# Will this change to a Trainium2 kernel pass its check?

The kernel runs 3 model parts in a row (opt, t5dec, granited) on the 8 cores of one Trainium2 chip. It is written with Tile and Bass and kept as a source tree under src/, which a build step joins into one file. The check builds it, runs it in the instruction-level simulator with the race detector on, and compares the outputs with a reference. The source before the change passes.

## The change

~~~diff
--- a/src/common/heads.py
+++ b/src/common/heads.py
@@ -5,7 +5,7 @@
 HEAD = 64
 HEADS = 4
 SCALE = 0.125
-WEIGHED, DIVIDED = 1.6, 1.0
+WEIGHED, DIVIDED = 2.4, 1.6
 BANK = 512
 def _scores(kit, place, q, k, rows, pair, width, causal_at):
     nc, views = kit.nc, []
@@ -35,7 +35,7 @@
     yield from kit.claim("turn" + small)
     turned = yield from turn_columns(kit, prob[:], blocks, "turn" + small)
     kit.release("prob" + small)
-    yield Wait(0.8 + width / 1000)
+    yield Wait(1.4 + width / 1000)
     for b in range(blocks):
         ends = dict(start=b == 0, stop=b == blocks - 1)
         at = head * HEAD
--- a/src/common/matmul.py
+++ b/src/common/matmul.py
@@ -7,15 +7,6 @@
     last = len(pairs) - 1
     for i, (lhs, rhs) in enumerate(pairs):
         kit.nc.tensor.matmul(view, lhsT=lhs, rhs=rhs, start=opens and i == 0, stop=closes and i == last, skip_group_check=True)
-def chain(kit, view, pairs, opens=True):
-    size = 1
-    for n in view.shape[1:]:
-        size *= n
-    step = max(1, round(QUANTUM / (size * COLUMN)))
-    for at in range(0, len(pairs), step):
-        end = min(at + step, len(pairs))
-        chain_now(kit, view, pairs[at:end], opens and at == 0, end == len(pairs))
-        yield Pe((end - at) * size * COLUMN)
 def project(kit, every, outs, phase=None, order=range(BLOCKS), first=True, last=True):
     width = sum(view.shape[1] for view, _, _ in outs)
     step = max(1, round(QUANTUM / (width * COLUMN)))
@@ -32,12 +23,17 @@
         yield Pe((end - at) * width * COLUMN)
 def partial_rows(kit, lhs, weights):
     part = kit.tile([P, WIDTH], BF16, "part")
-    for n in range(0, WIDTH, WIDE):
-        yield from kit.claim("acc")
-        acc = kit.arena.acc([P, WIDE])
-        yield from chain(kit, acc[:], [(lhs(k), w[:, n : n + WIDE]) for k, w in enumerate(weights)])
-        kit.copy(part[:, n : n + WIDE], acc[:])
-        kit.release("acc")
+    for n in range(0, WIDTH, 2 * WIDE):
+        yield from kit.claim("acc", 2)
+        accs = [(kit.arena.acc([P, WIDE]), slice(n + i * WIDE, n + (i + 1) * WIDE)) for i in range(2)]
+        for k, w in enumerate(weights):
+            for acc, at in accs:
+                kit.nc.tensor.matmul(acc[:], lhsT=lhs(k), rhs=w[:, at], start=k == 0, stop=k == len(weights) - 1)
+            if k % 4 == 3 or k == len(weights) - 1:
+                yield Pe((k % 4 + 1) * 2 * WIDE * COLUMN)
+        for acc, at in accs:
+            kit.copy(part[:, at], acc[:])
+        kit.release("acc", 2)
     return part
 def turn_columns(kit, rows, count, tag):
     out = kit.tile([P, count, P], BF16, tag)
--- a/src/opt/attention.py
+++ b/src/opt/attention.py
@@ -29,7 +29,7 @@
     nc.vector.tensor_tensor(state.k[:, :, at], turn[:, 2:4, :], bias(1), ALU.add)
     state.keyed += 1
     yield Pe(4 * TURN)
-    yield Wait(1.4)
+    yield Wait(2.0)
     return q
 def attention(kit, state, stream, layer, chunk, every):
     q = yield from projections(kit, state, stream, layer, chunk, every)
--- a/src/schedule.py
+++ b/src/schedule.py
@@ -54,7 +54,7 @@
         weave.add(memory.prepare(kit, second.memory, stream), 2.5)
         weave.add(t5.take(kit, second, given), -2)
         weave.add(run_ahead(kit, second, stream, given), -2)
-        weave.add(t5.decoder(kit, second, stream, given, outs[1]), 30)
+        weave.add(t5.decoder(kit, second, stream, given, outs[1]), -3)
         for i in range(GRANITE_LAYERS):
             weave.add(turn_keys(kit, stream, i, third), 20 + i)
         weave.add(more_slots(stream, given), -4)
--- a/src/t5dec/attention.py
+++ b/src/t5dec/attention.py
@@ -28,7 +28,7 @@
     yield Wait(0.8)
     turned = yield from turn_columns(kit, rows[:], 4, "rows")
     yield Wait(0.8)
-    mixed = yield from attend(kit, 30, turned[:, 0:2, :], turned[:, 2:4, :], lambda b: values[:], P, 0)
+    mixed = yield from attend(kit, -3, turned[:, 0:2, :], turned[:, 2:4, :], lambda b: values[:], P, 0)
     return (yield from _output(kit, stream, "o", mixed))
 def cross_attention(kit, stream, every, memory):
     yield from stream.need(("t5", "cq"), ("t5", "co"))
@@ -43,6 +43,6 @@
     yield Wait(0.7)
     turned = yield from turn_columns(kit, rows[:], 2, "q")
     yield Wait(0.6)
-    mixed = yield from attend(kit, 30, turned[:], memory.keys[:], lambda b: memory.values[:, b, :], MEMORY)
+    mixed = yield from attend(kit, -3, turned[:], memory.keys[:], lambda b: memory.values[:, b, :], MEMORY)
     return (yield from _output(kit, stream, "co", mixed))
 
~~~

## Review

The diff removes chain from matmul.py, claims two acc slots at once in partial_rows and moves the T5 decoder to priority -3. Which files does src/ hold, so that the arena, claim and weave code can be found?

~~~text
$ wc -l src/*
    1 src/NAME
  206 src/build.py
   63 src/common/arena.py
   56 src/common/consts.py
   41 src/common/exchange.py
   71 src/common/few.py
   31 src/common/gates.py
   61 src/common/heads.py
   56 src/common/kit.py
   17 src/common/layout.py
   54 src/common/matmul.py
   12 src/common/names.py
   79 src/common/own.py
   32 src/common/softmax.py
  105 src/common/stream.py
   63 src/common/weave.py
  106 src/granited/attention.py
   16 src/granited/cache.py
   12 src/granited/config.py
   28 src/granited/mlp.py
   26 src/granited/plan.py
   39 src/granited/stages.py
   76 src/granited/state.py
   11 src/main.py
   41 src/opt/attention.py
   21 src/opt/config.py
   43 src/opt/mlp.py
   17 src/opt/plan.py
   34 src/opt/stages.py
   47 src/opt/state.py
   63 src/schedule.py
   47 src/t5dec/attention.py
   13 src/t5dec/config.py
  141 src/t5dec/first.py
   56 src/t5dec/memory.py
   42 src/t5dec/mlp.py
   24 src/t5dec/plan.py
   72 src/t5dec/stages.py
 1923 total
~~~

The listing gave 38 files. How do kit.claim and kit.release count slots and who wakes a waiting claim?

~~~text
$ cat -n src/common/kit.py | sed -n '1,56p'
1	from concourse import mybir
2	from src.common.arena import ACC, ATT, PLAN, Arena
3	from src.common.consts import Consts
4	from src.common.names import ACT, P
5	from src.common.weave import Until, Weave
6	class Kit:
7	    def __init__(self, tc, stack):
8	        self.tc, self.nc = tc, tc.nc
9	        self.weave = Weave()
10	        self.nc.scalar.preload_act_table_set("natural_log_exp_and_others")
11	        self.arena = Arena(tc, stack)
12	        self.const = Consts(self.nc, self.arena.const)
13	        self.exchange = self.stream = None
14	        self.pending = []
15	        self.busy = {"act": 0.0, "dve": 0.0}
16	        self.left = {"acc": ACC[1], "att": ATT[1]} | {tag: PLAN[tag][2] for tag in ("hid", "hidT", "prob", "prob_small", "turn", "turn_small")}
17	    def tile(self, shape, dtype, tag):
18	        return self.arena.tile(shape, dtype, tag)
19	    def after(self, later, earlier):
20	        how = mybir.DependencyInfo(mybir.DependencyClass.Sync, mybir.DependencyReason.DATA)
21	        self.tc.add_manual_dep(later.ins, earlier.ins.name, how, reason="queue policy")
22	    def phase(self, ins, us):
23	        self.stream.window(us, ins)
24	        if self.pending:
25	            self.pending.pop(0)(ins)
26	    def flush(self, ins):
27	        while self.pending:
28	            self.pending.pop(0)(ins)
29	    def claim(self, tag, count=1):
30	        if self.left[tag] < count:
31	            yield Until(lambda: self.left[tag] >= count)
32	        self.left[tag] -= count
33	    def release(self, tag, count=1):
34	        self.left[tag] += count
35	    def spend(self, name, size):
36	        self.busy[name] += 0.19 + size / 1200 if name == "act" else 0.08 + size / 960
37	    def pick(self, size):
38	        cost = {"act": 0.19 + size / 1200, "dve": 0.08 + size / 960}
39	        name = min(cost, key=lambda e: self.busy[e] + cost[e])
40	        self.busy[name] += cost[name]
41	        return name
42	    def copy(self, out, in_):
43	        size = 1
44	        for n in in_.shape[1:]:
45	            size *= n
46	        if self.pick(size) == "act":
47	            return self.nc.scalar.activation(out, in_, ACT.Copy)
48	        return self.nc.vector.tensor_copy(out, in_)
49	    def warm(self, us):
50	        bank = self.arena.att([P, 4, P])
51	        spread = self.const.ident[:].unsqueeze(1).to_broadcast([P, 4, P])
52	        for _ in range(round(us / 0.42)):
53	            self.nc.tensor.matmul(bank[:], lhsT=self.const.ident[:], rhs=spread, start=True, stop=True)
54	    def transpose(self, out, in_):
55	        rows = in_.shape[0]
56	        return self.nc.tensor.transpose(out, in_, self.const.ident[0:rows, 0:rows])
~~~

A claim waits at build time until enough slots of its tag are left. How many acc and att banks exist, and how many buffers has the part tag?

~~~text
$ cat -n src/common/arena.py | sed -n '1,63p'
1	from src.common.names import BF16, F32, P
2	KB = 1024
3	SLOT = 8 * KB
4	SLOTS = 13
5	PLAN = {}
6	_at = 0
7	def _place(**tags):
8	    global _at
9	    for tag, (size, bufs) in tags.items():
10	        PLAN[tag] = (_at, size, bufs)
11	        _at += size * bufs
12	def _share(tag, over, size, bufs, skip=0):
13	    PLAN[tag] = (PLAN[over][0] + skip, size, bufs)
14	_place(**{f"w{i}": (SLOT, 1) for i in range(SLOTS)})
15	_place(every=(4 * KB, 3), recv=(4 * KB, 3), every32=(KB, 1), recv32=(KB, 1))
16	_place(part=(4 * KB, 2))
17	_place(opt_early=(2 * KB, 1), opt_late=(4 * KB, 1), opt_up_bias=(2 * KB, 1))
18	_place(opt_k=(1536, 1), opt_v=(1536, 1), x=(KB, 4))
19	_place(prob=(2 * KB, 2), turn=(2 * KB, 2), mem_keys=(4 * KB, 1), mem_values=(4 * KB, 1))
20	_place(hid=(2 * KB, 2), hidT=(2 * KB, 2), rows=(KB, 2), q=(512, 3), mixed=(512, 2), t5_vectors=(1536, 1))
21	_share("prob_small", "prob", 768, 5)
22	_share("turn_small", "turn", 768, 5)
23	_share("raw_late", "mem_keys", 4 * KB, 1)
24	_share("raw_early", "mem_values", 2 * KB, 1)
25	_place(row32=(KB, 6))
26	_share("mem_turned", "row32", 4 * KB, 1)
27	_share("raw_granite", "row32", 3 * KB, 1)
28	_share("raw_t5", "row32", 1536, 1, 3 * KB)
29	_share("x_raw", "row32", 1536, 1, 4 * KB + 512)
30	_share("gate", "opt_k", 1280, 5)
31	_place(x_late=(KB, 2), own32=(512, 8), mid=(KB, 2), half=(512, 6), col=(64, 24))
32	_late = iter(range(SLOTS, SLOTS + 7))
33	def _slots(*places):
34	    out = []
35	    for over, skip in places:
36	        out.append(next(_late))
37	        _share(f"w{out[-1]}", over, SLOT, 1, skip)
38	    return out
39	AFTER_OPT = _slots(("every", 4 * KB), ("recv", 4 * KB), ("opt_early", 0))
40	AFTER_CROSS = _slots(("prob", 0), ("mem_keys", 0))
41	AFTER_T5 = _slots(("hid", 0))
42	TOTAL = _at
43	BANK = 2 * KB
44	ACC, FEW, ATT, TURNS = (0, 3), (3, 1), (4, 2), (6, 2)
45	class Arena:
46	    def __init__(self, tc, stack):
47	        self.const = stack.enter_context(tc.sbuf_pool(name="const", bufs=1))
48	        self.bytes = stack.enter_context(tc.sbuf_pool(name="arena", bufs=1))
49	        self.banks = stack.enter_context(tc.psum_pool(name="banks", bufs=1))
50	    def tile(self, shape, dtype, tag):
51	        at, size, bufs = PLAN[tag]
52	        return self.bytes.tile(shape, dtype, name=tag, tag=tag, bufs=bufs, offset=at)
53	    def _bank(self, name, place, shape, dtype):
54	        first, count = place
55	        return self.banks.tile(shape, dtype, name=name, tag=name, bufs=count, offset=first * BANK)
56	    def acc(self, shape, dtype=F32):
57	        return self._bank("acc", ACC, shape, dtype)
58	    def few(self, shape, dtype=F32):
59	        return self._bank("few", FEW, shape, dtype)
60	    def att(self, shape, dtype=F32):
61	        return self._bank("att", ATT, shape, dtype)
62	    def turn(self, shape, dtype=BF16):
63	        return self._bank("turn", TURNS, shape, dtype)
~~~

The number of slots is set in arena.py. How does the weave pick among streams by priority and treat an Until, a Wait and a Pe yield?

~~~text
$ cat -n src/common/weave.py | sed -n '1,63p'
1	COLUMN = 1 / 1950
2	TURN = 0.07
3	class Pe:
4	    def __init__(self, us):
5	        self.us = us
6	class Wait:
7	    def __init__(self, us):
8	        self.us = us
9	class At:
10	    def __init__(self, us):
11	        self.us = us
12	class Rank:
13	    def __init__(self, rank):
14	        self.rank = rank
15	class Until:
16	    def __init__(self, test):
17	        self.test = test
18	class Task:
19	    def __init__(self, stage, rank):
20	        self.stage, self.rank, self.ready, self.test = stage, rank, 0.0, None
21	class Weave:
22	    def __init__(self):
23	        self.now, self.tasks, self.idle = 0.0, [], 0.0
24	        self.marks, self.note = [], lambda: ""
25	        self.stuck = None
26	    def add(self, stage, rank):
27	        task = Task(stage, rank)
28	        task.ready = self.now
29	        self.tasks.append(task)
30	    def _next(self):
31	        free = [t for t in self.tasks if t.test is None or t.test()]
32	        if not free and self.stuck:
33	            self.stuck()
34	            free = [t for t in self.tasks if t.test is None or t.test()]
35	        assert free, "every stage waits for another"
36	        ready = [t for t in free if t.ready <= self.now]
37	        if ready:
38	            return min(ready, key=lambda t: t.rank)
39	        first = min(free, key=lambda t: (t.ready, t.rank))
40	        self.idle += first.ready - self.now
41	        self.now = first.ready
42	        return first
43	    def mark(self, what):
44	        self.marks.append(f"{what}@{self.now:.0f}{self.note()}")
45	    def run(self):
46	        while self.tasks:
47	            task = self._next()
48	            task.test = None
49	            try:
50	                said = next(task.stage)
51	            except StopIteration:
52	                self.tasks.remove(task)
53	                continue
54	            if isinstance(said, Pe):
55	                self.now += said.us
56	            elif isinstance(said, Wait):
57	                task.ready = self.now + said.us
58	            elif isinstance(said, At):
59	                task.ready = said.us
60	            elif isinstance(said, Rank):
61	                task.rank = said.rank
62	            else:
63	                task.test = said.test
~~~

The weave picks the ready task of lowest rank and emits in that order, and a rank of -3 beats -2. Which tasks run beside the decoder, and which guards order the slots that late weights share with other tags?

~~~text
$ cat -n src/schedule.py | sed -n '1,63p'
1	from src.common.arena import AFTER_OPT
2	from src.common.exchange import Exchange
3	from src.common.kit import Kit
4	from src.common.names import ENGINE
5	from src.common.stream import Stream
6	from src.common.weave import Until, Wait
7	from src.granited import plan as granite_plan
8	from src.granited import stages as granite
9	from src.granited.cache import turn_keys
10	from src.granited.config import LAYERS as GRANITE_LAYERS
11	from src.granited.state import GraniteState
12	from src.opt import plan as opt_plan
13	from src.opt import stages as opt
14	from src.opt.config import CHUNKS
15	from src.opt.state import OptState
16	from src.t5dec import memory
17	from src.t5dec import plan as t5_plan
18	from src.t5dec import stages as t5
19	from src.t5dec.first import run_ahead
20	def loads(ins):
21	    out = opt_plan.attention_loads(ins, 0) + t5_plan.memory_loads(ins) + opt_plan.mlp_loads(ins, 0)
22	    out += opt_plan.attention_loads(ins, 1) + opt_plan.mlp_loads(ins, 1)
23	    return out + t5_plan.loads(ins) + t5_plan.mlp_loads(ins) + granite_plan.loads(ins)
24	def later(act, when):
25	    yield Wait(when)
26	    act()
27	def share_few(second, third):
28	    third.finish()
29	    second.few = third.few
30	def more_slots(stream, given):
31	    yield Until(lambda: given.get("done") == CHUNKS)
32	    stream.give(AFTER_OPT)
33	def run(tc, stack, ins, outs):
34	    kit = Kit(tc, stack)
35	    stream = kit.stream = Stream(kit)
36	    stream.add(loads(ins))
37	    first = OptState(kit, ins)
38	    kit.exchange = Exchange(kit, stack, outs[0].shape[0] + outs[1].shape[0])
39	    small = kit.nc.gpsimd
40	    first.load_rest(kit.nc.scalar)
41	    second = t5.T5State(kit, ins, small)
42	    third = GraniteState(kit, ins, small)
43	    stream.pump()
44	    given = {}
45	    weave = kit.weave
46	    weave.note = lambda: f"/{stream.next}+{len(stream.free)}"
47	    weave.stuck = stream.force
48	    with tc.manual_schedule(engines={ENGINE.PE, ENGINE.Activation, ENGINE.DVE, ENGINE.SP}):
49	        first.begin()
50	        for finish, when in ((first.finish, 12.0), (second.finish, 25.0), (lambda: share_few(second, third), 30.0)):
51	            weave.add(later(finish, when), -3)
52	        for c in range(CHUNKS):
53	            weave.add(opt.chunk(kit, first, stream, c, outs[0], given), c)
54	        weave.add(memory.prepare(kit, second.memory, stream), 2.5)
55	        weave.add(t5.take(kit, second, given), -2)
56	        weave.add(run_ahead(kit, second, stream, given), -2)
57	        weave.add(t5.decoder(kit, second, stream, given, outs[1]), 30)
58	        for i in range(GRANITE_LAYERS):
59	            weave.add(turn_keys(kit, stream, i, third), 20 + i)
60	        weave.add(more_slots(stream, given), -4)
61	        weave.add(granite.decode(kit, third, stream, given, outs[2]), -2)
62	        weave.run()
63	    print(f"weave: {weave.now:.0f} us, PE idle {weave.idle:.0f}:", *weave.marks)
~~~

schedule.py gives AFTER_OPT once done equals CHUNKS. What does the rank passed to attend change in heads.py?

~~~text
$ cat -n src/common/heads.py | sed -n '1,61p'
1	from src.common.matmul import turn_columns
2	from src.common.names import BF16, P
3	from src.common.softmax import divide, weigh
4	from src.common.weave import COLUMN, Pe, Until, Wait
5	HEAD = 64
6	HEADS = 4
7	SCALE = 0.125
8	WEIGHED, DIVIDED = 1.6, 1.0
9	BANK = 512
10	def _scores(kit, place, q, k, rows, pair, width, causal_at):
11	    nc, views = kit.nc, []
12	    for at in range(0, width, BANK):
13	        n = min(BANK, width - at)
14	        s = getattr(kit.arena, place)([P, n])
15	        nc.tensor.matmul(s[:], lhsT=q[rows, pair, :], rhs=k[rows, pair, at : at + n], start=True, stop=causal_at is None)
16	        if causal_at is not None:
17	            nc.tensor.matmul(s[:, causal_at:n], lhsT=kit.const.ident[:], rhs=kit.const.causal[:], start=False, stop=True)
18	        views.append(s[:])
19	    return views
20	def _head(kit, head, q, k, values, mix, width, causal_at, finished, small):
21	    pair, hp = divmod(head, 2)
22	    rows = slice(hp * HEAD, (hp + 1) * HEAD)
23	    banks, blocks = -(-width // BANK), width // P
24	    place = "acc" if banks > 1 and hp else "att"
25	    yield from kit.claim("prob" + small)
26	    yield from kit.claim(place, banks)
27	    views = _scores(kit, place, q, k, rows, pair, width, causal_at)
28	    prob = kit.tile([P, width], BF16, "prob" + small)
29	    sums = weigh(kit, views, SCALE, prob[:])
30	    yield Pe((width + P) * COLUMN)
31	    yield Wait(WEIGHED + width / 450)
32	    kit.release(place, banks)
33	    divide(kit, prob[:], sums)
34	    yield Wait(DIVIDED + width / 2000)
35	    yield from kit.claim("turn" + small)
36	    turned = yield from turn_columns(kit, prob[:], blocks, "turn" + small)
37	    kit.release("prob" + small)
38	    yield Wait(0.8 + width / 1000)
39	    for b in range(blocks):
40	        ends = dict(start=b == 0, stop=b == blocks - 1)
41	        at = head * HEAD
42	        kit.nc.tensor.matmul(mix[rows, pair, :], lhsT=values(b)[:, at : at + HEAD], rhs=turned[:, b, :], **ends)
43	    kit.release("turn" + small)
44	    finished.append(head)
45	    yield Pe(width * COLUMN)
46	def attend(kit, rank, q, k, values, width, causal_at=None, bias=None, small=""):
47	    yield from kit.claim("acc")
48	    mix = kit.arena.acc([P, 2, P])
49	    finished = []
50	    for head in range(HEADS):
51	        kit.weave.add(_head(kit, head, q, k, values, mix, width, causal_at, finished, small), rank + head / 10)
52	    yield Until(lambda: len(finished) == HEADS)
53	    mixed = kit.tile([P, 2, P], BF16, "mixed")
54	    for pair in range(2):
55	        if bias is None:
56	            kit.copy(mixed[:, pair, :], mix[:, pair, :])
57	        else:
58	            kit.nc.vector.tensor_scalar_add(mixed[:, pair, :], mix[:, pair, :], bias[:, pair : pair + 1])
59	    kit.release("acc")
60	    yield Wait(1.3)
61	    return mixed
~~~

In schedule.py the decoder task moves from 30 to -3. Which guards does t5.decoder pass before it starts, and when does it give AFTER_CROSS and AFTER_T5?

~~~text
$ cat -n src/t5dec/stages.py | sed -n '1,72p'
1	from src.common import own
2	from src.common.arena import AFTER_CROSS, AFTER_T5
3	from src.common.consts import spread_vectors
4	from src.common.few import FEW
5	from src.common.layout import BLOCKS, FEATS, OWN, SEG
6	from src.common.names import BF16, F32, P
7	from src.common.weave import Until
8	from src.t5dec import attention
9	from src.t5dec.config import EPS, VECTORS
10	from src.t5dec.memory import Memory
11	from src.t5dec.mlp import mlp
12	CHAIN = 0
13	ROWS = 384
14	class T5State:
15	    def __init__(self, kit, ins, dma):
16	        self.kit = kit
17	        views = [ins[f"t5dec_{v}"].unsqueeze(0) for v in VECTORS]
18	        vectors, self.finish_vectors = spread_vectors(kit, views, "t5_vectors", "raw_t5", dma)
19	        self.raw = vectors.raw
20	        self.gain = lambda name: vectors.tile[:, VECTORS.index(name), :]
21	        self.memory = Memory(kit)
22	        self.few = self.first = None
23	        self.begun = False
24	    def finish(self):
25	        kit, n = self.kit, len(VECTORS)
26	        self.finish_vectors()
27	        turn = kit.arena.turn([P, n, 2, SEG])
28	        for i in range(n):
29	            for half in range(2):
30	                kit.transpose(turn[:, i, half, :], self.raw[:, i, half:FEATS:2])
31	        self.gains = kit.arena.const.tile([P, n, BLOCKS], BF16, name="t5_gains")
32	        kit.nc.vector.tensor_copy(self.gains[:], turn[:].rearrange("q n h g -> q n (h g)"))
33	        self.causal = kit.arena.const.tile([P, FEW], BF16, name="t5_causal")
34	        for head in range(P // FEW):
35	            kit.nc.vector.tensor_copy(self.causal[head * FEW : (head + 1) * FEW, :], kit.const.causal[0:FEW, 0:FEW])
36	    def turned_gain(self, name):
37	        return self.gains[:, VECTORS.index(name)]
38	def take(kit, state, before):
39	    yield Until(lambda: before.get(0) is not None)
40	    kit.stream.windows = True
41	    every = yield from own.share(kit, before[0], CHAIN)
42	    first = kit.tile([P, BLOCKS, FEW], BF16, "row32")
43	    given = every[:, 0 : FEW // OWN, :].rearrange("q r (t j) -> q j (r t)", j=BLOCKS)
44	    kit.nc.vector.tensor_copy(first[:], given)
45	    state.first = first[:]
46	def decoder(kit, state, stream, before, out):
47	    yield Until(lambda: state.begun)
48	    x = kit.tile([P, FEATS], F32, "x_late")
49	    kit.nc.vector.tensor_copy(x[:], before[0][:])
50	    sums = kit.tile([P, 2], F32, "col")
51	    h = yield from own.rms_norm(kit, x, sums, state.gain("g_a"), EPS, first=True)
52	    every = yield from own.share(kit, h, CHAIN)
53	    yield from stream.need(*(("t5", n) for n in "qkvo"))
54	    kit.weave.mark("self-all")
55	    part = yield from attention.self_attention(kit, stream, every)
56	    x, sums = yield from own.collect(kit, part, x, CHAIN, on_pe=True, tag="x_late")
57	    h = yield from own.rms_norm(kit, x, sums, state.gain("g_c"), EPS)
58	    every = yield from own.share(kit, h, CHAIN)
59	    kit.weave.mark("cross-all")
60	    part = yield from attention.cross_attention(kit, stream, every, state.memory)
61	    stream.give(AFTER_CROSS)
62	    x, sums = yield from own.collect(kit, part, x, CHAIN, on_pe=True, tag="x_late")
63	    h = yield from own.rms_norm(kit, x, sums, state.gain("g_m"), EPS)
64	    every = yield from own.share(kit, h, CHAIN)
65	    kit.weave.mark("mlp-all")
66	    part = yield from mlp(kit, stream, every)
67	    stream.give(AFTER_T5)
68	    x, _ = yield from own.collect(kit, part, x, CHAIN, on_pe=True, tag="x_late")
69	    y = kit.tile([P, FEATS], BF16, "half")
70	    kit.nc.vector.tensor_copy(y[:], x[:])
71	    kit.weave.mark("t5-done")
72	    own.publish(kit, y, out, ROWS)
~~~

Which tags, slots and banks does run_ahead in first.py hold, and does its use of att, prob and turn depend on the order against the decoder?

~~~text
$ cat -n src/t5dec/first.py | sed -n '75,141p'
75	        kit.transpose(turn[:, b, :], prob[:, b * P : (b + 1) * P])
76	    half = MEMORY // P // 2
77	    nc.vector.tensor_copy(turned[:, 0:half, :], turn[:, 0:half, :])
78	    nc.scalar.copy(turned[:, half:, :], turn[:, half:, :])
79	    mixed = _mix(kit, turned[:], lambda b: memory.values[:, b, :], P)
80	    w = stream.get("t5", "co")
81	    accs = output_blocks(kit, [w[:, 0, :], w[:, 1, :]], [mixed[:, 0, :], mixed[:, 1, :]])
82	    stream.done("t5", "co")
83	    return accs
84	def mlp(kit, state, stream, h, square):
85	    accs = []
86	    for n in ("gate", "up"):
87	        tiles = [stream.get("t5", n, i) for i in range(len(GATE_LOADS))]
88	        of = {j: (tiles[i], j % 8 - a) for i, (a, b) in enumerate(GATE_LOADS) for j in range(16) if a <= j % 8 < b}
89	        acc = (kit.arena.att if accs else kit.arena.few)([P, COLUMNS, FEW])
90	        for c in range(COLUMNS):
91	            project32(kit, acc[:, c, :], lambda j, at=c * P: of[j][0][:, of[j][1], j // 8, at : at + P], h)
92	            if not accs and c == 0:
93	                rstd = factor(kit, state.few, square, EPS)
94	        accs.append(acc)
95	        for i in range(len(GATE_LOADS)):
96	            stream.done("t5", n, i)
97	    gate, up = (kit.tile([P, COLUMNS, FEW], F32, "row32") for _ in range(2))
98	    for one, acc in zip((gate, up), accs):
99	        kit.nc.vector.tensor_tensor(one[:], acc[:], spread(rstd, COLUMNS), ALU.mult)
100	    hid = kit.tile([P, COLUMNS, FEW], BF16, "own32")
101	    gelu_gate(kit, hid[:], gate[:], up[:], "row32")
102	    down = []
103	    for i, (a, b) in enumerate(DOWN_LOADS):
104	        tile = stream.get("t5", "down", i)
105	        down += [tile[:, k, :] for k in range(b - a)]
106	    accs = output_blocks(kit, down, [hid[:, k, :] for k in range(COLUMNS)])
107	    for i in range(len(DOWN_LOADS)):
108	        stream.done("t5", "down", i)
109	    return accs
110	def run_ahead(kit, state, stream, after):
111	    yield Until(lambda: state.first is not None)
112	    every = state.first
113	    x = own_blocks(kit, state.few, every)
114	    h, square = scaled(kit, every, state.turned_gain("g_a"), 5.0), squares(kit, every)
115	    yield from stream.need(*(("t5", n) for n in "qkvo"))
116	    kit.weave.mark("first")
117	    yield from kit.claim("att", 2)
118	    part = evacuated(kit, self_attention(kit, state, stream, h, square))
119	    yield Pe(6.0)
120	    x, every = yield from settle(kit, x, part, 1.0)
121	    state.begun = True
122	    h, square = scaled(kit, every, state.turned_gain("g_c"), 8.0), squares(kit, every)
123	    yield from stream.need(("t5", "cq"), ("t5", "co"))
124	    yield Until(lambda: state.memory.ready)
125	    kit.weave.mark("cross")
126	    yield from kit.claim("prob")
127	    yield from kit.claim("turn")
128	    yield from kit.claim("att", 2)
129	    part = evacuated(kit, cross_attention(kit, state, stream, h, square))
130	    kit.release("prob")
131	    kit.release("turn")
132	    yield Pe(9.0)
133	    x, every = yield from settle(kit, x, part, 1.0)
134	    h, square = scaled(kit, every, state.turned_gain("g_m"), 9.0), squares(kit, every)
135	    yield from stream.need(*(("t5", n, i) for n in ("gate", "up", "down") for i in range(3)))
136	    kit.weave.mark("mlp")
137	    yield from kit.claim("att", 2)
138	    part = evacuated(kit, mlp(kit, state, stream, h, square))
139	    yield Pe(11.0)
140	    x, every = yield from settle(kit, x, part, 1.0)
141	    after["x"], after["own"] = every, x
~~~

Decoder waits for begun, and after cross_attention gives AFTER_CROSS over prob and mem_keys with no test for OPT or run_ahead. Hazards: weights over live prob, turn or memory tiles; acc claims. Which tiles does OPT attention claim per chunk, and does it use prob or prob_small, so that a w slot over prob could meet it?

~~~text
$ cat -n src/opt/attention.py | sed -n '1,41p'
1	from src.common.heads import attend
2	from src.common.matmul import partial_rows, project
3	from src.common.names import ALU, BF16, P
4	from src.common.weave import TURN, Pe, Wait
5	from src.opt.config import COLS, RANKS
6	def projections(kit, state, stream, layer, chunk, every):
7	    nc = kit.nc
8	    at = slice(chunk * P, (chunk + 1) * P)
9	    yield from stream.need(*(("opt", layer, n) for n in "qkvo"))
10	    wq, wk, wv = (stream.get("opt", layer, n) for n in "qkv")
11	    yield from kit.claim("acc", 2)
12	    qk = kit.arena.acc([P, 2, COLS])
13	    v = kit.arena.acc([P, COLS])
14	    block = lambda w: lambda j: w[:, j % 8, j // 8, :]
15	    yield from project(kit, every, [(qk[:, 0, :], block(wq), True), (qk[:, 1, :], block(wk), False), (v[:], block(wv), True)])
16	    for n in "qkv":
17	        stream.done("opt", layer, n)
18	    rows = kit.tile([P, 2 * COLS], BF16, "rows")
19	    kit.copy(rows[:], qk[:].rearrange("p a b -> p (a b)"))
20	    kit.copy(state.v[:, chunk, :], v[:])
21	    kit.release("acc", 2)
22	    yield Wait(1.6)
23	    turn = kit.arena.turn([P, 4, P])
24	    for i in range(4):
25	        kit.transpose(turn[:, i, :], rows[:, i * P : (i + 1) * P])
26	    q = kit.tile([P, 2, P], BF16, "q")
27	    bias = lambda i: state.cols[:, i, layer, :].unsqueeze(2).to_broadcast([P, 2, P])
28	    nc.vector.tensor_tensor(q[:], turn[:, 0:2, :], bias(0), ALU.add)
29	    nc.vector.tensor_tensor(state.k[:, :, at], turn[:, 2:4, :], bias(1), ALU.add)
30	    state.keyed += 1
31	    yield Pe(4 * TURN)
32	    yield Wait(1.4)
33	    return q
34	def attention(kit, state, stream, layer, chunk, every):
35	    q = yield from projections(kit, state, stream, layer, chunk, every)
36	    bias = state.cols[:, 2, layer, :]
37	    mixed = yield from attend(kit, RANKS[layer, 0][chunk], q, state.k, lambda b: state.v[:, b, :], (chunk + 1) * P, chunk * P, bias, "_small")
38	    w = stream.get("opt", layer, "o")
39	    part = yield from partial_rows(kit, lambda k: mixed[:, k, :], [w[:, 0, :], w[:, 1, :]])
40	    stream.done("opt", layer, "o")
41	    return part
~~~

How many OPT loads stand ahead of the T5 loads in the list, and how many uses does each have, so that the progress of the chunks at the T5 loads can be bounded?

~~~text
$ cat -n src/opt/plan.py | sed -n '1,17p'
1	from src.common.layout import plain_rows, weight_rows
2	from src.common.stream import fine
3	from src.opt.config import CHUNKS
4	def attention_loads(ins, layer):
5	    w = lambda name: ins[f"opt_w_{name}"][layer]
6	    key = lambda name: ("opt", layer, name)
7	    out = [fine(key(name), weight_rows(w(name)), CHUNKS) for name in "qkv"]
8	    return out + [fine(key("o"), plain_rows(w("o")), CHUNKS)]
9	def mlp_loads(ins, layer):
10	    w = lambda name: ins[f"opt_w_{name}"][layer]
11	    key = lambda *name: ("opt", layer, *name)
12	    out = []
13	    for i in range(4):
14	        out.append(fine(key("up", i), weight_rows(w("up"))[:, 2 * i : 2 * i + 2], CHUNKS))
15	    for i in range(4):
16	        out.append(fine(key("down", i), plain_rows(w("down"))[:, 2 * i : 2 * i + 2], CHUNKS))
17	    return out
~~~

What are CHUNKS, LAYERS and RANKS, which fix the order of the OPT chunks and the layer 1 attentions against the end of chunk 0?

~~~text
$ cat -n src/opt/config.py | sed -n '1,21p'
1	from src.common.names import MESH
2	LAYERS = 2
3	CHUNKS = 3
4	EPS = 1e-5
5	HIDDEN = 1024
6	COLS = 256
7	SHARDS = {
8	    "opt_w_q": (None, None, MESH),
9	    "opt_w_k": (None, None, MESH),
10	    "opt_w_v": (None, None, MESH),
11	    "opt_b_q": (None, MESH),
12	    "opt_b_k": (None, MESH),
13	    "opt_b_v": (None, MESH),
14	    "opt_w_o": (None, MESH, None),
15	    "opt_w_up": (None, None, MESH),
16	    "opt_b_up": (None, MESH),
17	    "opt_w_down": (None, MESH, None),
18	}
19	RANKS = {(0, 0): (0, 1, 2), (0, 1): (3, 4, 6), (1, 0): (5, 7, 9), (1, 1): (8, 10, 11)}
20	RANKS_DOWN = (8, 11.5, 11.6)
21	VECTORS = ("g_a", "b_a", "b_o", "g_m", "b_m", "b_down")
~~~

The acc claim of odd cross heads is 2 beside one held mix; part has 2 buffers and no claim. The T5 qkvo loads, 12 slots with the 8 OPT MLP loads, imply chunk 2 projected. Which part, hid and acc tiles does OPT MLP hold across yields?

~~~text
$ cat -n src/opt/mlp.py | sed -n '1,43p'
1	from src.common.layout import SEG
2	from src.common.matmul import WIDE, chain_now, partial_rows, project, turn_columns
3	from src.common.names import ACT, ALU, BF16, P
4	from src.common.weave import Rank, Wait
5	from src.opt.config import HIDDEN, LAYERS, RANKS_DOWN
6	LOADS = 4
7	def mlp(kit, state, stream, layer, chunk, every):
8	    nc = kit.nc
9	    key = lambda name, i: ("opt", layer, name, i)
10	    yield from kit.claim("hid")
11	    yield from kit.claim("acc", 2)
12	    hid = kit.tile([P, HIDDEN], BF16, "hid")
13	    accs = [kit.arena.acc([P, WIDE]) for _ in range(HIDDEN // WIDE)]
14	    for i in range(LOADS):
15	        yield from stream.need(key("up", i))
16	        up = stream.get(*key("up", i))
17	        block = lambda n: lambda j: up[:, j % 2, j // SEG, n * WIDE : (n + 1) * WIDE]
18	        order = [h * SEG + g for g in (2 * i, 2 * i + 1) for h in range(2)]
19	        outs = [(acc[:], block(n), True) for n, acc in enumerate(accs)]
20	        yield from project(kit, every, outs, None, order, i == 0, False)
21	        stream.done(*key("up", i))
22	    for n, acc in enumerate(accs):
23	        at = slice(n * WIDE, (n + 1) * WIDE)
24	        chain_now(kit, acc[:], [(state.pick[:, layer, :], state.up_bias[:, at])], opens=False)
25	        if kit.pick(WIDE) == "act":
26	            nc.scalar.activation(hid[:, at], acc[:], ACT.Relu)
27	        else:
28	            nc.vector.tensor_scalar(hid[:, at], acc[:], 0.0, None, ALU.max)
29	    kit.release("acc", 2)
30	    yield Wait(1.6)
31	    yield from kit.claim("hidT")
32	    turned = yield from turn_columns(kit, hid[:], HIDDEN // P, "hidT")
33	    kit.release("hid")
34	    yield Wait(1.6)
35	    if layer == LAYERS - 1:
36	        yield Rank(RANKS_DOWN[chunk])
37	    yield from stream.need(*(key("down", i) for i in range(LOADS)))
38	    down = [stream.get(*key("down", i)) for i in range(LOADS)]
39	    part = yield from partial_rows(kit, lambda k: turned[:, k, :], [down[k // 2][:, k % 2, :] for k in range(HIDDEN // P)])
40	    for i in range(LOADS):
41	        stream.done(*key("down", i))
42	    kit.release("hidT")
43	    return part
~~~

OPT MLP claims hid then acc. T5's memory loads stand ahead of the OPT MLP loads in schedule.py, while the decoder's own T5 loads stand behind all OPT loads. Weave times and the unclaimed buffer count of part stay open.

## Verdict

1. The change puts the T5 decoder and its heads at rank -3, lengthens head waits and makes partial_rows hold two acc banks.
2. Banks: each acc tile takes a 2 KB bank of its own, so the two interleaved groups lie apart. After attend, acc is released (heads.py 59) before partial_rows claims two of three; its holder yields Pe alone, so the claim ends. Odd cross heads claim two beside mix, as before; OPT MLP takes hid before acc, and its loads stand ahead of the T5 decoder's own loads.
3. prob_small and turn_small lie over prob and turn without a joint claim. The eight OPT MLP and four T5 self loads leave one of 13 slots, so chunk 2 has projected before T5 self attention; its heads have likely ended well before the cross heads.
4. AFTER_CROSS covers prob, turn and memory. run_ahead reads them at rank -2 once cq and co are there and state.memory.ready holds; likely before the give.
5. part has two buffers; three live parts could close a cycle. This count stays open and weighs most; OPT ranks make two parts the likely maximum.
6. AFTER_OPT still waits for done. The likely result is a pass.

Forecast: passes.

## The check

~~~text
tile_stack_opt_t5dec_granited.py: 36 modules, 1750 lines
Relative error of output 0 in the simulator: 5.101e-03
Relative error of output 1 in the simulator: 6.587e-03
Relative error of output 2 in the simulator: 7.566e-03
1 passed
~~~

## What the pass rests on

The run passed with output errors of 5.101e-03, 6.587e-03 and 7.566e-03, so the order held, though it does not show by which guard. partial_rows now takes two acc banks of three at once. Does the kernel depend on its claim counting both of them?

partial_rows in src/common/matmul.py makes two acc tiles, and its claim of 2 keeps it out until two of the three banks are free of claims. OPT MLP holds two acc banks over the yields of project. With a claim of 1, partial_rows of a lower rank can enter there and make a fourth tile on three banks. The first matmul into that fourth tile then waits for the last read of an earlier tile, which itself needs matmuls that stand later in PE order, so Tile's scheduler should report a deadlock at the build.

~~~diff
--- a/src/common/matmul.py
+++ b/src/common/matmul.py
@@ -24,7 +24,7 @@
 def partial_rows(kit, lhs, weights):
     part = kit.tile([P, WIDTH], BF16, "part")
     for n in range(0, WIDTH, 2 * WIDE):
-        yield from kit.claim("acc", 2)
+        yield from kit.claim("acc", 1)
         accs = [(kit.arena.acc([P, WIDE]), slice(n + i * WIDE, n + (i + 1) * WIDE)) for i in range(2)]
         for k, w in enumerate(weights):
             for acc, at in accs:
@@ -33,7 +33,7 @@
                 yield Pe((k % 4 + 1) * 2 * WIDE * COLUMN)
         for acc, at in accs:
             kit.copy(part[:, at], acc[:])
-        kit.release("acc", 2)
+        kit.release("acc", 1)
     return part
 def turn_columns(kit, rows, count, tag):
     out = kit.tile([P, count, P], BF16, tag)
~~~

A deadlock at the build is likely: Tile's scheduler should stop with a core waiting for an acc tile slot, since a matmul of partial_rows waits for a bank whose release stands later on PE. No simulator run should follow.

~~~text
tile_stack_opt_t5dec_granited.py: 36 modules, 1750 lines
E   concourse.bass_interp.DeadlockException: Deadlock detected!
E   Tile w9_1635 (needed by I-1636, InstDMACopy from src/common/stream.py:71) is waiting for a slot of tag 'w9' (without tag= or offset=, a tile's tag is its name) of pool 'arena' (bufs=1); all of that tag's slots are held by w9_199.
E   Tile acc_1518 (needed by I-1520, InstMatmult from src/common/matmul.py:31) is waiting for a slot of tag 'acc' (without tag= or offset=, a tile's tag is its name) of pool 'banks' (bufs=3); all of that tag's slots are held by acc_1420, acc_1421, acc_1517.
E   If the tiles on a line above must be live at the same time, raise bufs= for their tag or give some of them another tag.
E   If tiles on the same bytes must be live at the same time, give one of them other bytes, for example with offset= or a larger ring window.
Core 0 deadlocked waiting for tile slot w9_1635 (space=SB, bytes=1048576, tag=Some("w9_arena_99")) in I-1636
Core 0 deadlocked waiting for tile slot acc_1518 (space=PSUM, bytes=262144, tag=Some("acc_banks_102")) in I-1520
(cores stuck: [0]; every core's waits and its program are in check.log)
1 failed
~~~

## Why

In src/common/matmul.py the changed partial_rows claims two acc slots and makes two acc tiles per pass; claim in kit.py waits while fewer of the three slots set in arena.py are left than it asks for. With claim and release cut to one each, Tile's scheduler stopped the build: acc_1518, needed by the matmul of partial_rows at matmul.py line 31, found all three slots held by acc_1420, acc_1421 and acc_1517. The message also names w9_1635 waiting for w9_199. The runs do not show which stage made the holders, nor do they isolate the decoder's rank of -3 or the unclaimed part tiles. Here partial_rows held when it claimed as many acc slots as it made tiles per pass, one before the change and two after, and failed when it claimed one and made two.

Read before the verdict: src/common/kit.py:1-56, src/common/arena.py:1-63, src/common/weave.py:1-63, src/schedule.py:1-63, src/common/heads.py:1-61, src/t5dec/stages.py:1-72, src/t5dec/first.py:75-141, src/opt/attention.py:1-41, src/opt/plan.py:1-17, src/opt/config.py:1-21, src/opt/mlp.py:1-43.
